# Will this change to a Trainium2 kernel pass its check?

The kernel runs 3 model parts in a row (qformer, siglip, santa) on the 8 cores of one Trainium2 chip. It is written with Tile and Bass and kept as a source tree under src/, which a build step joins into one file. The check builds it, runs it in the instruction-level simulator with the race detector on, and compares the outputs with a reference. The source before the change passes.

## The change

~~~diff
--- a/src/common/exchange.py
+++ b/src/common/exchange.py
@@ -1,22 +1,37 @@
 from concourse import mybir
 from concourse.replica_groups import get_cc_xor_peer_info
+from src.common.arena import F32
 ALL = [list(range(8))]
 POOL, SP = mybir.EngineType.Pool, mybir.EngineType.SP
 class Exchanges:
-    def __init__(self, k, names, shared):
+    def __init__(self, k, names, shared, gated, put):
         self.k = k
-        self.manager = k.tc.collective(replica_groups=ALL, shared_outs=[t[:] for t in shared], sems=len(names))
+        self.manager = k.tc.collective(replica_groups=ALL, shared_outs=[t[:] for t in shared], sems=len(names) + 1)
         self.c = self.manager.__enter__()
-        self.sem = dict(zip(names, self.c.sems))
+        *sems, self.local = self.c.sems
+        self.sem = dict(zip(names, sems))
+        self.gates = {n: put(f"gate_{n}", [1, 2], F32) for n in gated}
+    def _local(self, name):
+        return self.local if name in self.gates else None
+    def _sent(self, inc, sources):
+        self.c.wait_inc(self.local, inc, acquire_for_writing=sources, block_collective=True)
+    def _open(self, name):
+        self.k.nc.gpsimd.memset(self.gates[name][:], 0.0)
     def _send(self, name, got, given, **pattern):
-        inc = self.c.remote_dma_broadcast_einops(got, given, remote_sem=self.sem[name], **pattern)
+        inc = self.c.remote_dma_broadcast_einops(got, given, remote_sem=self.sem[name], local_sem=self._local(name), **pattern)
         self.c.wait_inc(self.sem[name], inc, acquire=[got])
+        if name in self.gates:
+            self._sent(self.k.nc.gpsimd.remote_dma_broadcast_local_sem_inc, [given])
+            self._open(name)
     def scatter_heads(self, name, got, given, rest):
         inc = self.c.remote_dma_broadcast_einops(got[:, 0:8, :], given[:], remote_sem=self.sem[name], rearrange="R p S f -> S p R f")
         for h in range(2):
             out, src = got[64 * h : 64 * h + 64, 8, :], rest[32 * h : 32 * h + 8, :, :]
-            inc += self.c.remote_dma_broadcast_einops(out, src, remote_sem=self.sem[name], rearrange="R p S f -> S (R p) f")
+            local = self._local(name) if h else None
+            inc += self.c.remote_dma_broadcast_einops(out, src, remote_sem=self.sem[name], local_sem=local, rearrange="R p S f -> S (R p) f")
         self.c.wait_inc(self.sem[name], inc, acquire=[got[:]])
+        self._sent(self.k.nc.gpsimd.remote_dma_broadcast_local_sem_inc, [src])
+        self._open(name)
     def gather(self, name, got, given):
         self._send(name, got, given, repeat="R p f -> S p R f")
     def _to(self, arm, rank):
@@ -36,9 +51,14 @@
         for arm in self.k.tc.SwitchCoreId([POOL], n=128):
             rank = arm.logical % 8
             e = rank % 2
+            how = dict(remote_sem=self.sem[name], local_sem=self._local(name))
             for h in (1 - e, e):
-                self.c.remote_dma(got[:, e, :], given[h][:], remote_sem=self.sem[name], **self._to(arm, rank - e + h))
+                self.c.remote_dma(got[:, e, :], given[h][:], **how, **self._to(arm, rank - e + h))
+            if name in self.gates:
+                self._sent(2 * 16, [g[:] for g in given])
         self.c.wait_inc(self.sem[name], 2 * 16, acquire=[got[:]])
+        if name in self.gates:
+            self._open(name)
     def on_first(self, engine):
         for arm in self.k.tc.SwitchCoreId([engine], n=128):
             if not arm.logical % 8:
--- a/src/common/setup.py
+++ b/src/common/setup.py
@@ -10,11 +10,11 @@
             act.dma_start(out=view, in_=source).then_inc(sem, 16)
             s.counted(sem, 16, t)
         ones = s.dve.did(nc.vector.memset(c.ones[:], 1.0))
-        s.dve.did(nc.vector.memset(k.warm.source[:], 1.0))
+        s.hand(c.ones, ones)
+        s.hand(k.warm.source, s.dve.did(nc.vector.memset(k.warm.source[:], 1.0)))
         c.identity(k, s, ones)
-    k.act_pid = act.partition_id()
-    for t, view, source in qformer_load.value_weights(k, p):
-        k.stream.load(t, (view, source), queue=act)
+    qformer_load.norm_vectors(k, k.stack2)
+    more_vectors(k, "vectors2", act, k.stack2)
     with Section(k, "setup") as s:
         k.pid = sp.partition_id()
         for i, (t, view, source) in enumerate(qformer_load.own_weights(k, p)):
@@ -32,8 +32,6 @@
         for stack in (k.stack3, k.stack4):
             s.pool.settle()
             s.pool.did(nc.gpsimd.memset(stack.raw[:], 0.0))
-    qformer_load.norm_vectors(k, k.stack2)
-    more_vectors(k, "vectors2", act, k.stack2)
 def more_vectors(k, name, queue, stack, extra=()):
     parts, sem = [*stack.parts, *[x for _, *xs in extra for x in xs]], k.stream.take()
     with Section(k, name) as s:
--- a/src/common/stream.py
+++ b/src/common/stream.py
@@ -21,6 +21,6 @@
                 queue.keepalive_nop([queue.lower_ap(gate[:])])
             for view, source in pieces:
                 queue.dma_start(out=view, in_=source).then_inc(sem, 16)
-    def after(self, buffer):
-        self.gate = buffer
+    def after(self, name):
+        self.gate = self.k.x.gates[name]
 
--- a/src/qformer/inputs.py
+++ b/src/qformer/inputs.py
@@ -3,13 +3,14 @@
 ALU = mybir.AluOpType
 def turn_x(k, s, p):
     nc = k.nc
-    xT = p.xT[:].rearrange("p j (c i) -> p j c i", i=32)
+    xT, marks = p.xT[:].rearrange("p j (c i) -> p j c i", i=32), []
     for g, (rows, tokens, slots) in enumerate(((96, slice(0, 12), slice(0, 8)), (80, slice(12, 32), slice(0, 4)), (80, slice(12, 32), slice(4, 8)))):
         ps, ins = turn_blocks(k, [p.x_nat[g][:, 128 * j : 128 * j + 128] for j in range(6)], g, rows)
         a = s.pe.did(ins)
-        s.dve.wait(a)
-        a = s.dve.did(nc.vector.tensor_copy(xT[:, :, slots, tokens], ps.rearrange("p j (c i) -> p j c i", c=slots.stop - slots.start)))
-    s.hand(p.xT, a)
+        line, copy = (s.act, nc.scalar.copy) if g == 1 else (s.dve, nc.vector.tensor_copy)
+        line.wait(a)
+        marks.append(line.did(copy(xT[:, :, slots, tokens], ps.rearrange("p j (c i) -> p j c i", c=slots.stop - slots.start))))
+    s.hand(p.xT, *marks)
 def turn_own(k, s, p, bank, vectors):
     ps, ins = turn_blocks(k, [p.x_own[:, 128 * j : 128 * j + 128] for j in range(6)], bank, 32)
     a = s.pe.did(ins)
--- a/src/qformer/layer.py
+++ b/src/qformer/layer.py
@@ -8,7 +8,7 @@
 ALU = mybir.AluOpType
 def self_half(k, p):
     with Section(k, "q_in") as s:
-        warm(k, 5)
+        warm(k, 6)
         inputs.turn_x(k, s, p)
     with Section(k, "q_self") as s:
         work = self_attention.project(k, s, p)
@@ -20,6 +20,7 @@
         inputs.turn_own(k, s, p, 3, k.stack2.turn(k, s, 4))
         memory.keys(k, s, p, 0, 6, turned)
         s.pe.wait(*turned.values())
+        k.stack3.turn(k, s, 2)
     with Section(k, "q_out0") as s:
         ps, a = project(k, s, lambda c: p.w_o[:, c, :], lambda c: p.mix_got[0][:, c, :], 8, 6, 0)
         marks = []
@@ -37,7 +38,6 @@
         for give in p.v_give:
             s.hand(give, (s.act, s.act.n), (s.dve, s.dve.n))
         cross_attention.queries(k, s, p)
-        k.stack3.turn(k, s, 0)
         warm(k, 6)
     k.x.within_pair("v", p.v, p.v_give)
 def cross_half(k, p):
--- a/src/qformer/load.py
+++ b/src/qformer/load.py
@@ -16,9 +16,9 @@
         stack.add("q_" + n, k.ins["qformer_" + n][:], 6)
     for h in range(2):
         stack.add(f"q_b_ck{h}", k.ins["qformer_b_ck"][64 * h : 64 * h + 128], 1)
-    stack.add("q_b_cq", k.ins["qformer_b_cq"][own_columns(k.act_pid)], 1)
     return stack.parts
 def later_vectors(k, stack):
+    stack.add("q_b_cq", k.ins["qformer_b_cq"][own_columns(k.pid)], 1)
     for n in ("b_co", "g_c", "b_c", "b_down", "g_m", "b_m"):
         stack.add("q_" + n, k.ins["qformer_" + n][:], 6)
     stack.add("q_b_up", k.ins["qformer_b_up"][:], 3)
@@ -27,10 +27,8 @@
     return stack.parts
 def own_weights(k, p):
     own = own_columns(k.pid)
-    return [(t, t[:], blocks(k, n)[:, :, own]) for n, t in (("w_k", p.w_k), ("w_q", p.w_q))]
-def value_weights(k, p):
-    own = own_columns(k.act_pid)
-    return [(p.w_v, p.w_v[:], blocks(k, "w_v")[:, :, own]), (p.row_v, p.row_v[:], k.ins["qformer_b_v"][own].unsqueeze(0))]
+    parts = [(t, t[:], blocks(k, n)[:, :, own]) for n, t in (("w_k", p.w_k), ("w_q", p.w_q), ("w_v", p.w_v))]
+    return [*parts, (p.row_v, p.row_v[:], k.ins["qformer_b_v"][own].unsqueeze(0))]
 def first(k, p, st):
     x = k.ins["qformer_x"]
     src = k.ins["qformer_mem"].rearrange("(p t) f -> p t f", t=4)
--- a/src/schedule.py
+++ b/src/schedule.py
@@ -21,6 +21,7 @@
 from src.siglip import residual as siglip_residual
 from src.siglip.pack import pack
 from src.siglip.plan import Plan as SiglipPlan
+GATED = ("mix0", "v", "x1_0", "y_1", "s_x0_1", "s_mix", "s_x1_1", "s_y_1", "t_res", "t_q")
 class Memory:
     def __init__(self, a):
         self.kept = a.region("kept", 25 * 1024)
@@ -38,7 +39,7 @@
         put = m.kept.put
         self.sems = {n: tc.alloc_semaphore("line_" + n) for n in ("pe", "act", "dve", "pool")}
         self.consts, self.norm, self.attn = Consts(self, put), Norm(put), Scratch(put)
-        self.stack, self.stack2, self.stack3, self.stack4 = (Stack(put, f"stack{i}", n) for i, n in enumerate((3, 21, 47, 100)))
+        self.stack, self.stack2, self.stack3, self.stack4 = (Stack(put, f"stack{i}", n) for i, n in enumerate((3, 20, 48, 100)))
         columns = Columns(self.stack, self.stack2, self.stack3, self.stack4)
         self.col, self.wide, self.cols, self.col16 = columns.col, columns.wide, columns.cols, columns.col16
         self.stream, self.warm = Stream(self), Warm(put, BF)
@@ -63,43 +64,44 @@
     with tc.manual_schedule():
         halves = [*p.x, p.y, *s.x, s.y, t.h]
         names = ["k", "v", "mix0", "mix1", "y0", "s_mix", "y1", "t_res", "t_q", "t_mix", "t_y", *[n for h in halves for n in h.names()]]
-        k.x = Exchanges(k, names, [*p.shared(), *s.shared(), *t.shared(), k.y0_all, k.y1_all])
+        shared = [*p.shared(), *s.shared(), *t.shared(), k.y0_all, k.y1_all]
+        k.x = Exchanges(k, names, shared, GATED, m.kept.put)
         setup(k, p)
         qformer_load.first(k, p, st)
         qformer_load.later_vectors(k, k.stack3)
         more_vectors(k, "vectors3", k.nc.sync, k.stack3)
+        qformer.self_half(k, p)
+        st.after("mix0")
+        qformer_load.cross(k, p, st)
         extra = [*siglip_load.vectors(k, k.stack4), *santa_load.vectors(k, t, k.stack4)]
         more_vectors(k, "vectors4", k.nc.sync, k.stack4, extra)
-        qformer.self_half(k, p)
-        st.after(p.mix_got[0])
-        qformer_load.cross(k, p, st)
         qformer.first_out(k, p)
         qformer.cross_queries(k, p)
-        st.after(p.x[0].all[-1])
+        st.after("v")
         qformer_load.late(k, p, st)
         qformer_load.ffn_weights(k, p, st)
         santa_load.loads(k, t, st, ("w_k",))
         siglip_load.out_rest(k, st)
         qformer.cross_half(k, p)
         qformer.second_out(k, p)
-        st.after(p.x[1].all[-1])
+        st.after("x1_0")
         siglip_load.loads(k, s, st)
         qformer.ffn(k, p)
         pack(k, s)
-        st.after(p.y.got[1])
+        st.after("y_1")
         siglip_load.out_weights(k, s, st, slice(0, 4))
         siglip_load.down_rest(k, s, st)
+        between(k, p, s)
+        st.after("s_x0_1")
         siglip_load.up_rest(k, s, st)
-        between(k, p, s)
-        st.after(s.x[0].all[1])
         siglip_load.out_weights(k, s, st, slice(4, 8))
         siglip_load.up_weights(k, s, st)
         siglip.attention(k, s)
         natural(k, "y0_rows", p.y0T, p.y0, 6, (3,))
-        st.after(s.mix_got)
+        st.after("s_mix")
         siglip_load.down_weights(k, s, st)
         siglip.out(k, s)
-        st.after(s.x[1].all[1])
+        st.after("s_x1_1")
         santa_load.cache(k, "k_past", t.k_nat, st)
         for i in range(2):
             santa_load.half(k, st, "w_q", t.w_q, i)
@@ -107,16 +109,16 @@
         send(k, "y0", k.y0_all, p.y0, behind=s.x[1].all[1])
         siglip.ffn(k, s)
         santa.turn_keys(k, t)
-        st.after(s.y.got[1])
+        st.after("s_y_1")
         santa_load.cache(k, "v_past", t.v_nat, st)
         last(k, s, t)
-        st.after(t.h.all[1])
+        st.after("t_res")
         santa_load.half(k, st, "w_o", t.w_o, 0)
         santa.new_tokens(k, t)
         natural(k, "y1_rows", s.y1T, s.y1, 9, (6, 7))
         send(k, "y1", k.y1_all, s.y1)
         santa.queries_half(k, t)
-        st.after(t.q_got)
+        st.after("t_q")
         santa_load.half(k, st, "w_o", t.w_o, 1)
         for _ in k.x.on_first(SP):
             store(k, k.outs[0], k.y0_all)
~~~

## Review

The diff moves k.stack3.turn(k, s, ...) from cross_queries with bank 0 to the section after memory.keys with bank 2, and moves q_b_cq from stack2 to stack3. Which lines define the stacks and turn them, and which code reads act_pid, k.pid or q_b_cq?

~~~text
$ grep -rnE 'stack[234]?\b|\.turn\(|turn_blocks|act_pid|k\.pid|q_b_cq|class (Stack|Columns)' src
src/schedule.py:41:        self.stack, self.stack2, self.stack3, self.stack4 = (Stack(put, f"stack{i}", n) for i, n in enumerate((3, 21, 47, 100)))
src/schedule.py:42:        columns = Columns(self.stack, self.stack2, self.stack3, self.stack4)
src/schedule.py:69:        qformer_load.later_vectors(k, k.stack3)
src/schedule.py:70:        more_vectors(k, "vectors3", k.nc.sync, k.stack3)
src/schedule.py:71:        extra = [*siglip_load.vectors(k, k.stack4), *santa_load.vectors(k, t, k.stack4)]
src/schedule.py:72:        more_vectors(k, "vectors4", k.nc.sync, k.stack4, extra)
src/common/turn.py:2:def turn_blocks(k, views, bank, rows):
src/common/setup.py:15:    k.act_pid = act.partition_id()
src/common/setup.py:19:        k.pid = sp.partition_id()
src/common/setup.py:26:                for view, source in qformer_load.own_vectors(k, p, k.stack, half):
src/common/setup.py:28:                s.counted(sem, 16 * len(k.stack.parts), k.stack.raw)
src/common/setup.py:32:        for stack in (k.stack3, k.stack4):
src/common/setup.py:34:            s.pool.did(nc.gpsimd.memset(stack.raw[:], 0.0))
src/common/setup.py:35:    qformer_load.norm_vectors(k, k.stack2)
src/common/setup.py:36:    more_vectors(k, "vectors2", act, k.stack2)
src/common/setup.py:37:def more_vectors(k, name, queue, stack, extra=()):
src/common/setup.py:38:    parts, sem = [*stack.parts, *[x for _, *xs in extra for x in xs]], k.stream.take()
src/common/setup.py:42:        s.counted(sem, 16 * len(parts), stack.raw, *[t for t, *_ in extra])
src/common/vectors.py:2:class Stack:
src/common/vectors.py:28:class Columns:
src/qformer/self_attention.py:15:    turned = k.stack.turn(k, s, 7)
src/qformer/layer.py:15:        self_attention.run(k, s, p, work, lambda s: memory.turn(k, s, p, range(0, 1)))
src/qformer/layer.py:19:        turned = memory.turn(k, s, p, range(1, 6))
src/qformer/layer.py:20:        inputs.turn_own(k, s, p, 3, k.stack2.turn(k, s, 4))
src/qformer/layer.py:40:        k.stack3.turn(k, s, 0)
src/qformer/layer.py:64:        k.stack4.turn(k, s, 5)
src/qformer/inputs.py:2:from src.common.turn import turn_blocks
src/qformer/inputs.py:8:        ps, ins = turn_blocks(k, [p.x_nat[g][:, 128 * j : 128 * j + 128] for j in range(6)], g, rows)
src/qformer/inputs.py:14:    ps, ins = turn_blocks(k, [p.x_own[:, 128 * j : 128 * j + 128] for j in range(6)], bank, 32)
src/qformer/memory.py:3:from src.common.turn import turn_blocks
src/qformer/memory.py:15:        ps, ins = turn_blocks(k, views, TURN[g % len(TURN)], 128)
src/qformer/load.py:8:def own_vectors(k, p, stack, half):
src/qformer/load.py:9:    own = own_columns(k.pid)
src/qformer/load.py:11:        stack.add("q_" + name, k.ins["qformer_" + name][own], 1)
src/qformer/load.py:12:    stack.add("mask", half[k.pid, :], 1)
src/qformer/load.py:13:    return stack.parts
src/qformer/load.py:14:def norm_vectors(k, stack):
src/qformer/load.py:16:        stack.add("q_" + n, k.ins["qformer_" + n][:], 6)
src/qformer/load.py:18:        stack.add(f"q_b_ck{h}", k.ins["qformer_b_ck"][64 * h : 64 * h + 128], 1)
src/qformer/load.py:19:    stack.add("q_b_cq", k.ins["qformer_b_cq"][own_columns(k.act_pid)], 1)
(66 lines in all)
~~~

The grep showed stack3 and stack4 cleared by gpsimd in setup.py:32-34 and stack2 turned in layer.py:20, with turn_blocks banks named in memory.py:15 and in inputs.py:8 and 14. From the diff's setup.py hunks: where are c.ones, warm.source and stack2.raw written, what does more_vectors wait for, and does any memset of stack2 precede or follow the moved load?

~~~text
$ cat -n src/common/setup.py | sed -n '1,50p'
1	from src.common.lines import Section
2	from src.qformer import heads
3	from src.qformer import load as qformer_load
4	def setup(k, p):
5	    nc, c, act, sp, take = k.nc, k.consts, k.nc.scalar, k.nc.sync, k.stream.take
6	    half = c.masks(nc)
7	    with Section(k, "tokens") as s:
8	        for t, (view, source) in zip(p.x_nat, qformer_load.tokens(k, p)):
9	            sem = take()
10	            act.dma_start(out=view, in_=source).then_inc(sem, 16)
11	            s.counted(sem, 16, t)
12	        ones = s.dve.did(nc.vector.memset(c.ones[:], 1.0))
13	        s.dve.did(nc.vector.memset(k.warm.source[:], 1.0))
14	        c.identity(k, s, ones)
15	    k.act_pid = act.partition_id()
16	    for t, view, source in qformer_load.value_weights(k, p):
17	        k.stream.load(t, (view, source), queue=act)
18	    with Section(k, "setup") as s:
19	        k.pid = sp.partition_id()
20	        for i, (t, view, source) in enumerate(qformer_load.own_weights(k, p)):
21	            sem = take()
22	            sp.dma_start(out=view, in_=source).then_inc(sem, 16)
23	            s.counted(sem, 16, t)
24	            if i == 1:
25	                sem = take()
26	                for view, source in qformer_load.own_vectors(k, p, k.stack, half):
27	                    sp.dma_start(out=view, in_=source).then_inc(sem, 16)
28	                s.counted(sem, 16 * len(k.stack.parts), k.stack.raw)
29	        act.preload_act_table_set("natural_log_exp_and_others")
30	        c.fill(k, s)
31	        heads.zeros(k, s, p)
32	        for stack in (k.stack3, k.stack4):
33	            s.pool.settle()
34	            s.pool.did(nc.gpsimd.memset(stack.raw[:], 0.0))
35	    qformer_load.norm_vectors(k, k.stack2)
36	    more_vectors(k, "vectors2", act, k.stack2)
37	def more_vectors(k, name, queue, stack, extra=()):
38	    parts, sem = [*stack.parts, *[x for _, *xs in extra for x in xs]], k.stream.take()
39	    with Section(k, name) as s:
40	        for view, source in parts:
41	            queue.dma_start(out=view, in_=source).then_inc(sem, 16)
42	        s.counted(sem, 16 * len(parts), stack.raw, *[t for t, *_ in extra])
~~~

The stacks grep named class Stack at vectors.py:2 and class Columns at vectors.py:28. Which PSUM bank and SBUF tiles does Stack.turn use, which engines write and read them, what does it wait for, and how are the turned columns found by name?

~~~text
$ cat -n src/common/vectors.py | sed -n '1,60p'
1	from src.common.arena import BF, F32
2	class Stack:
3	    def __init__(self, put, name, rows, dtype=BF):
4	        self.rows, self.used, self.at, self.parts = rows, 0, {}, []
5	        self.raw = put(name + "_raw", [rows, 128], dtype)
6	        self.cols, self.cols16 = put(name + "_cols", [128, rows], F32), put(name + "_cols16", [128, rows], BF)
7	    def add(self, name, src, rows, width=128, start=0, spread=None):
8	        if name not in self.at:
9	            n = 4 if spread else rows
10	            self.at[name] = (self.used, n)
11	            self.used += n
12	        first, step = spread or (0, 1)
13	        r0 = self.at[name][0] + first
14	        assert self.used <= self.rows, name
15	        out = self.raw[r0 : r0 + step * (rows - 1) + 1 : step, start : start + width]
16	        self.parts.append((out, src.rearrange("(r w) -> r w", w=width)))
17	    def reserve(self, name, n):
18	        self.at[name] = (self.used, n)
19	        self.used += n
20	        assert self.used <= self.rows, name
21	        return self.raw[self.used - n : self.used, :]
22	    def turn(self, k, s, bank):
23	        ps = k.arena.bank(bank, BF)[:, 0 : self.rows]
24	        a = s.pe.did(k.nc.tensor.transpose(ps, self.raw[:], k.consts.ident[0 : self.rows, 0 : self.rows]))
25	        s.dve.wait(a)
26	        s.dve.did(k.nc.vector.tensor_copy(self.cols16[:], ps))
27	        return s.dve.did(k.nc.vector.tensor_copy(self.cols[:], ps))
28	class Columns:
29	    def __init__(self, *stacks):
30	        self.stacks = stacks
31	    def find(self, name):
32	        return next((st.cols, *st.at[name]) for st in self.stacks if name in st.at)
33	    def cols(self, name, at, n):
34	        cols, c, _ = self.find(name)
35	        return cols[:, c + at : c + at + n]
36	    def col16(self, name, i):
37	        return next(st.cols16[:, st.at[name][0] + i : st.at[name][0] + i + 1] for st in self.stacks if name in st.at)
38	    def col(self, name, i=0, parts=128, start=0):
39	        cols, c, _ = self.find(name)
40	        return cols[start : start + parts, c + i : c + i + 1]
41	    def wide(self, name, width, lo=0, hi=None):
42	        cols, c, rows = self.find(name)
43	        hi = rows if hi is None else hi
44	        return cols[:, c + lo : c + hi].unsqueeze(2).broadcast_to([128, hi - lo, width])
~~~

Stack.turn writes PSUM bank `bank` with the PE at vectors.py:24, and the DVE reads it after line 25. The earlier grep placed memory.turn's banks at memory.py:15. Which banks do memory.turn and memory.keys use, which engines empty them, and what does the PE wait for there?

~~~text
$ cat -n src/qformer/memory.py | sed -n '1,60p'
1	from concourse import mybir
2	from src.common.matmul import chain
3	from src.common.turn import turn_blocks
4	from src.qformer.plan import KEYS, TURN, VALUES
5	ALU = mybir.AluOpType
6	ACT = mybir.ActivationFunctionType
7	def turn(k, s, p, groups):
8	    freed = {}
9	    for g in groups:
10	        lo, hi = 2 * g, min(2 * g + 2, 11)
11	        nat, first = (p.mem_nat[0], 0) if hi <= 6 else (p.mem_nat[1], 6)
12	        if g - len(TURN) in freed:
13	            s.pe.wait(freed[g - len(TURN)])
14	        views = [nat[:, t, 128 * (j - first) : 128 * (j - first) + 128] for j in range(lo, hi) for t in range(4)]
15	        ps, ins = turn_blocks(k, views, TURN[g % len(TURN)], 128)
16	        a = s.pe.did(ins)
17	        line, copy = (s.act, k.nc.scalar.copy) if g in (1, 3) else (s.dve, k.nc.vector.tensor_copy)
18	        line.wait(a)
19	        freed[g] = line.did(copy(p.memT[:, lo:hi, :].rearrange("p j (t r) -> p (j t) r", r=128), ps))
20	        if g + len(TURN) not in groups:
21	            s.hand(TURN[g % len(TURN)], freed[g])
22	    return freed
23	def keys(k, s, p, lo, hi, turned={}):
24	    for i in range(lo, hi):
25	        j, h = divmod(i, 2)
26	        if i % 4 == 0 and i // 4 in turned:
27	            s.pe.wait(turned[i // 4])
28	        ins = k.nc.tensor.matmul(k.arena.bank(KEYS[h]), lhsT=p.w_ck[:, j, 64 * h : 64 * h + 128], rhs=p.memT[:, j, :], start=j == 0, stop=j == 10)
29	    return s.pe.did(ins)
30	def keys_out(k, s, p, h, ready):
31	    ps, bias, give = k.arena.bank(KEYS[h]), k.col(f"q_b_ck{h}"), p.k_give[h]
32	    line = (s.act, s.dve)[h]
33	    line.wait(ready)
34	    if h:
35	        a = line.did(k.nc.vector.tensor_scalar(give[:], ps, bias, None, ALU.add))
36	    else:
37	        a = line.did(k.nc.scalar.activation(give[:], ps, ACT.Identity, bias=bias))
38	    s.hand(KEYS[h], a)
39	    s.hand(give, a)
40	def values(k, s, p, banks):
41	    nc = k.nc
42	    for b in banks:
43	        bank = VALUES[b]
44	        ps = k.arena.bank(bank)[:, 0:384].rearrange("p (t c) -> p t c", c=192)
45	        for t in range(2):
46	            at = 128 * (2 * b + t)
47	            ins = chain(nc, ps[:, t, :], [(p.memT[:, j, at : at + 128], p.w_cv[:, j, :]) for j in range(11)])
48	        a = s.pe.did(ins)
49	        line, copy = (s.dve, nc.vector.tensor_copy) if b else (s.act, nc.scalar.copy)
50	        line.wait(a)
51	        for h in range(2):
52	            out = p.v_give[h][:, 256 * b : 256 * b + 256].rearrange("p (t c) -> p t c", c=128)
53	            a = line.did(copy(out, ps[:, :, 64 * h : 64 * h + 128]))
54	        s.hand(bank, a)
~~~

The class Section is imported in setup.py:1 from src.common.lines. How do did, wait, hand, counted and settle work?

~~~text
$ cat -n src/common/lines.py | sed -n '1,80p'
1	import re
2	class Line:
3	    def __init__(self, engine, sem):
4	        self.engine, self.sem, self.n = engine, sem, 0
5	    def did(self, ins):
6	        ins.then_inc(self.sem, 1)
7	        self.n += 1
8	        return self, self.n
9	    def wait(self, *marks):
10	        for line, n in marks:
11	            self.engine.wait_ge(line.sem, n)
12	    def touch(self, *places):
13	        for place in places:
14	            first = [slice(0, 1)] * (len(place.shape) - 1) + [slice(0, 2)]
15	            self.did(self.engine.memzero(place[tuple(first)]))
16	        self.settle()
17	    def settle(self):
18	        if self.n:
19	            self.engine.wait_ge(self.sem, self.n)
20	class Section:
21	    def __init__(self, k, name):
22	        self.k, self.name, self.done, self.handed = k, name, {}, set()
23	        nc = k.nc
24	        engines = {"pe": nc.tensor, "act": nc.scalar, "dve": nc.vector, "pool": nc.gpsimd}
25	        self.pe, self.act, self.dve, self.pool = (Line(e, k.sems[n]) for n, e in engines.items())
26	        self.lines = self.pe, self.act, self.dve, self.pool
27	    def hand(self, tensor, *marks):
28	        tensor = self.k.arena.psum[tensor] if isinstance(tensor, int) else tensor
29	        for line, n in marks:
30	            self.done.setdefault((line.sem, n), []).append(tensor[:])
31	        self.handed.add(tensor.name)
32	    def counted(self, sem, total, *tensors):
33	        self.done[(sem, total)] = [t[:] for t in tensors]
34	        self.handed.update(t.name for t in tensors)
35	    def __enter__(self):
36	        self.guard = self.k.tc.tile_critical(name=self.name, done=self.done)
37	        self.guard.__enter__()
38	        return self
39	    def __exit__(self, kind, value, trace):
40	        if kind is None:
41	            tensors = self.k.arena.tensors
42	            for line in self.lines:
43	                if not line.n:
44	                    continue
45	                body = " ".join(str(i) for i in self.k.nc.cur_bb.bb.instructions if str(i.engine) == str(line.engine.engine))
46	                named = dict.fromkeys(re.findall(r"sym_ap\(([^)]*)\)", body))
47	                rest = [tensors[n][:] for n in named if n in tensors and n not in self.handed]
48	                self.done.setdefault((line.sem, line.n), []).extend(rest)
49	        return self.guard.__exit__(kind, value, trace)
~~~

The diff changes layer.py at the q_in warm count, at the turn_own section and in cross_queries, and the stacks grep gave layer.py:15, 19, 20, 40 and 64. Which sections, banks and waits stand between the moved stack3.turn and the projection in q_out0?

~~~text
$ cat -n src/qformer/layer.py | sed -n '1,75p'
1	from concourse import mybir
2	from src.common.ffn import down, up
3	from src.common.lines import Section
4	from src.common.out_proj import project
5	from src.common.warm import warm
6	from src.qformer import cross_attention, inputs, memory, residual, self_attention
7	from src.qformer.config import FF_BLOCKS
8	ALU = mybir.AluOpType
9	def self_half(k, p):
10	    with Section(k, "q_in") as s:
11	        warm(k, 5)
12	        inputs.turn_x(k, s, p)
13	    with Section(k, "q_self") as s:
14	        work = self_attention.project(k, s, p)
15	        self_attention.run(k, s, p, work, lambda s: memory.turn(k, s, p, range(0, 1)))
16	    k.x.scatter("mix0", p.mix_got[0][:], p.mix_give[:])
17	def first_out(k, p):
18	    with Section(k, "q_keys") as s:
19	        turned = memory.turn(k, s, p, range(1, 6))
20	        inputs.turn_own(k, s, p, 3, k.stack2.turn(k, s, 4))
21	        memory.keys(k, s, p, 0, 6, turned)
22	        s.pe.wait(*turned.values())
23	    with Section(k, "q_out0") as s:
24	        ps, a = project(k, s, lambda c: p.w_o[:, c, :], lambda c: p.mix_got[0][:, c, :], 8, 6, 0)
25	        marks = []
26	        fill = [lambda s: memory.keys(k, s, p, 6, 9), lambda s: memory.keys(k, s, p, 9, 12)]
27	        fill += [lambda s: marks.append(memory.keys(k, s, p, 12, 22)), lambda s: memory.keys_out(k, s, p, 1, marks[0])]
28	        residual.close(k, s, p, ps, (a,), ("q_g_a", "q_b_a", None), fill)
29	        memory.keys_out(k, s, p, 0, marks[0])
30	    p.x[0].send(k)
31	    k.x.within_pair("k", p.kT, p.k_give)
32	def cross_queries(k, p):
33	    with Section(k, "q_cross_q") as s:
34	        memory.values(k, s, p, (0,))
35	        cross_attention.query_bias(k, s, p)
36	        memory.values(k, s, p, (1,))
37	        for give in p.v_give:
38	            s.hand(give, (s.act, s.act.n), (s.dve, s.dve.n))
39	        cross_attention.queries(k, s, p)
40	        k.stack3.turn(k, s, 0)
41	        warm(k, 6)
42	    k.x.within_pair("v", p.v, p.v_give)
43	def cross_half(k, p):
44	    with Section(k, "q_cross") as s:
45	        s.act.touch(k.attn.pT, k.attn.recip)
46	        s.dve.touch(k.attn.diag, k.attn.maxes, p.mix_give)
47	        cross_attention.run(k, s, p)
48	        warm(k, 7)
49	    k.x.scatter("mix1", p.mix_got[1][:], p.mix_give[:])
50	def second_out(k, p):
51	    with Section(k, "q_out1") as s:
52	        s.dve.wait(p.b_co.make(k, s, lambda c, j: p.w_co[:, c, 128 * j : 128 * j + 128], 8, "q_b_cv", [(0, 6, 128, "q_b_co", 0)], 3))
53	        s.dve.did(k.nc.vector.tensor_tensor(p.xb[:], p.xb[:], p.b_co.wide(6, 32), ALU.add))
54	        s.dve.settle()
55	        ps, a = project(k, s, lambda c: p.w_co[:, c, :], lambda c: p.mix_got[1][:, c, :], 8, 6, 0)
56	        residual.close(k, s, p, ps, (a,), ("q_g_c", "q_b_c", "q_b_down"), [lambda s: warm(k, 2), lambda s: warm(k, 3)])
57	        p.b_up.make(k, s, lambda j, m: p.w_up[:, j, 128 * m : 128 * m + 128], 6, "q_b_c", [(0, 3, 128, "q_b_up", 0)], 4)
58	        warm(k, 18)
59	        k.nc.scalar.preload_act_table_set("gelu_apprx_tanh_and_others")
60	    p.x[1].send(k)
61	def ffn(k, p):
62	    with Section(k, "q_ffn") as s:
63	        marks = up(k, s, p.w_up, p.x[1], FF_BLOCKS, p.b_up.col, p.hid, (0, 1, 2))
64	        k.stack4.turn(k, s, 5)
65	        down(k, s, p.w_down, p.hid, marks, p.y, 0, FF_BLOCKS, (3, 4))
66	    p.y.send(k, 0)
67	    with Section(k, "q_down") as s:
68	        down(k, s, p.w_down, p.hid, [], p.y, 1, FF_BLOCKS, (6,))
69	        k.nc.scalar.preload_act_table_set("natural_log_exp_and_others")
70	        warm(k, 16)
71	    p.y.send(k, 1)
72	def close(k, s, p):
73	    s.dve.touch(k.norm.near, p.r, p.y0T)
74	    ps, a = p.y.fold(k, s, 0)
75	    fill = [lambda s: warm(k, 2), lambda s: warm(k, 3), lambda s: warm(k, 4)]
~~~

Four hazards arise: bank 2, handed over early at memory.py:21 if TURN holds it (the later stack3.turn read gets no new mark), local semaphore counts across sends, gate reads against memsets, and semaphore sequence on the loads. Which banks do TURN, KEYS and VALUES hold?

~~~text
$ grep -rnE '^(TURN|KEYS|VALUES|[A-Z_, ]+ ?)= ?.*[0-9]|bank\(|\bbank\b.*=|psum|project\(|def (warm|add|ordered|wide_bank|query_bias)|SUMS|ROWS?\b' src/qformer
src/qformer/self_attention.py:9:def project(k, s, p):
src/qformer/self_attention.py:11:    kps, qps = a.bank(3)[:, 0:256], a.bank(4)[:, 0:256]
src/qformer/self_attention.py:12:    vps = a.bank(6)[:, 0:256].rearrange("p (t c) -> p t c", c=128)
src/qformer/config.py:1:EPS = 1e-5
src/qformer/config.py:2:SCALE = 0.125
src/qformer/config.py:3:FF_BLOCKS = (128, 128, 128)
src/qformer/layer.py:14:        work = self_attention.project(k, s, p)
src/qformer/layer.py:24:        ps, a = project(k, s, lambda c: p.w_o[:, c, :], lambda c: p.mix_got[0][:, c, :], 8, 6, 0)
src/qformer/layer.py:55:        ps, a = project(k, s, lambda c: p.w_co[:, c, :], lambda c: p.mix_got[1][:, c, :], 8, 6, 0)
src/qformer/plan.py:5:SELF = Rings(rows=(0, 1), shifted=(2, 3), sums=(5,), outputs=(4,))
src/qformer/plan.py:6:CROSS = Rings(rows=(0, 1), shifted=(2, 3), sums=(5,), outputs=(4, 6))
src/qformer/plan.py:7:TURN = (7, 0, 1, 2)
src/qformer/plan.py:8:KEYS, VALUES = (6, 5), (4, 1)
src/qformer/plan.py:9:CUTS = (0, 6)
src/qformer/memory.py:28:        ins = k.nc.tensor.matmul(k.arena.bank(KEYS[h]), lhsT=p.w_ck[:, j, 64 * h : 64 * h + 128], rhs=p.memT[:, j, :], start=j == 0, stop=j == 10)
src/qformer/memory.py:31:    ps, bias, give = k.arena.bank(KEYS[h]), k.col(f"q_b_ck{h}"), p.k_give[h]
src/qformer/memory.py:43:        bank = VALUES[b]
src/qformer/memory.py:44:        ps = k.arena.bank(bank)[:, 0:384].rearrange("p (t c) -> p t c", c=192)
src/qformer/cross_attention.py:6:def query_bias(k, s, p):
src/qformer/cross_attention.py:12:    ps = k.arena.bank(3)[:, 0:256]
~~~

plan.py:7 gives TURN = (7, 0, 1, 2): group 3 uses bank 2, handed at freed[3] by ACT, so the stack3.turn DVE reads carry no mark for it. Next the diff's exchange.py hunk: where does the library define local_sem, acquire_for_writing, block_collective and remote_dma_broadcast_local_sem_inc?

~~~text
$ grep -rnE 'local_sem_inc|acquire_for_writing|block_collective|def (wait_inc|remote_dma\b|remote_dma_broadcast_einops|remote_dma_broadcast)' lib/concourse
(library or docs, not printed)
~~~

tile.py:607-806 holds the collective's local_sem rules and wait_inc, while open_sends.py:656 is part of a message that asks for a wait executed by Pool. Since the diff puts one wait inside SwitchCoreId arms and one semaphore behind the sends of ten gated exchanges, what do these rules require of counts, sources, slots and where the wait stands?

~~~text
$ cat -n lib/concourse/tile.py | sed -n '620,699p'
(library or docs, not printed)
~~~

For a send with local_sem the rules ask that its increment and sources be announced in the arm that issued it, and that Pool run a wait covering the slot's sends ahead of the following REBASE; the diff's _sent calls have that form. Bank 2 stays open, because freed[3] frees it before stack3.turn's two DVE reads. Which banks do the shared helpers (warm, project) write, and which exchange names and arena limits stand in src/common?

~~~text
$ grep -rnE 'bank|def names|k\.x\.|def put|class (Region|Arena|Half)|assert|raise|_rank|free|def warm' src/common
src/common/turn.py:2:def turn_blocks(k, views, bank, rows):
src/common/turn.py:4:    assert n * rows <= 1024
src/common/turn.py:5:    ps = k.arena.bank(bank, BF)[:, 0 : n * rows].rearrange("p (j r) -> p j r", r=rows)
src/common/turn.py:9:def turn_back(k, views, bank, cols):
src/common/turn.py:11:    assert n <= 8
src/common/turn.py:12:    ps = k.arena.bank(bank, BF)[0:cols, 0 : 128 * n]
src/common/norm.py:16:def layer_norm(k, s, x, ready, own, twice, width, eps, gain, bank, cuts, emit, fill=()):
src/common/norm.py:23:    mean, var = (k.arena.bank(b)[:, 0:width] for b in (bank, bank + 1))
src/common/norm.py:50:    s.hand(bank, centered)
src/common/norm.py:51:    s.hand(bank + 1, a)
src/common/halves.py:9:    def names(self):
src/common/halves.py:21:            k.x.gather(n, got[:], given[:].rearrange("p j t -> p (j t)"))
src/common/halves.py:26:    def names(self):
src/common/halves.py:29:        k.x.scatter(self.names()[i], self.got[i][:], self.give[i][:])
src/common/halves.py:30:    def fold(self, k, s, bank):
src/common/halves.py:31:        ps = k.arena.bank(bank)[:, 0 : 32 * self.cuts[-1]]
src/common/warm.py:5:def warm(k, n):
src/common/warm.py:7:        k.nc.tensor.matmul(k.arena.bank(BANK), lhsT=k.consts.ones[:], rhs=k.warm.source[:], start=True, stop=True)
src/common/arena.py:6:class Arena:
src/common/arena.py:12:        self.psum = [nc.alloc_psum_tensor(f"bank{i}", [128, 512], F32) for i in range(8)]
src/common/arena.py:19:        assert end <= SLAB, f"{name} ends at {end}, past the slab"
src/common/arena.py:26:        assert self.top <= SLAB, f"{name} ends at {self.top}"
src/common/arena.py:28:    def bank(self, i, dtype=F32):
src/common/arena.py:31:class Region:
src/common/arena.py:34:    def put(self, name, shape, dtype):
src/common/arena.py:36:        assert self.top <= self.start + self.size, f"{name} ends at {self.top - self.start} of {self.size} in {self.name}"
src/common/rows_out.py:4:def natural(k, name, srcT, nat, n, banks):
src/common/rows_out.py:8:            ps, ins = turn_back(k, [srcT[:, b + j, :] for j in range(m)], banks[i], 32)
src/common/rows_out.py:15:    k.x.to_first(name, rows[:, :], [early, late], behind)
src/common/vectors.py:14:        assert self.used <= self.rows, name
src/common/vectors.py:20:        assert self.used <= self.rows, name
src/common/vectors.py:22:    def turn(self, k, s, bank):
src/common/vectors.py:23:        ps = k.arena.bank(bank, BF)[:, 0 : self.rows]
src/common/ffn.py:5:def up(k, s, w, x, blocks, bias, hid, banks):
src/common/ffn.py:7:    ps = [k.arena.bank(banks[m])[0:n, 0:256] for m, n in enumerate(blocks)]
src/common/ffn.py:17:                s.hand(banks[m], marks[-1])
src/common/ffn.py:20:def down(k, s, w, hid, ready, y, i, blocks, banks):
src/common/ffn.py:27:        ps = k.arena.bank(banks[turn])[:, 0 : 256 * n]
src/common/ffn.py:38:        s.hand(banks[turn], marks[-1])
src/common/out_proj.py:4:def project(k, s, rows, mix, n_in, nb, bank):
(58 lines in all)
~~~

norm.py:23 takes views of banks `bank` and bank+1, so q_out0 may reach bank 2 if its caller passes 1 or 2, and Region.put asserts a size. The diff's _open fails for a name outside GATED. Which bank do layer_norm callers give, which names reach scatter_heads and within_pair, and do other lines read act_pid or fill kept?

~~~text
$ grep -rnE 'layer_norm\(|scatter_heads|within_pair|act_pid|x\.scatter|kept|Gathered\(|Halves\(|Sums\(|value_weights|class .*:$|^BANK|self\.[xyh] = |\.x\.sem' src
src/schedule.py:24:class Memory:
src/schedule.py:26:        self.kept = a.region("kept", 25 * 1024)
src/schedule.py:33:class State:
src/schedule.py:38:        put = m.kept.put
src/schedule.py:58:    k.x.scatter("t_res", t.res_got[:], t.res_give[:].rearrange("p (s f) -> p s f", s=8))
src/common/norm.py:6:class Norm:
src/common/norm.py:16:def layer_norm(k, s, x, ready, own, twice, width, eps, gain, bank, cuts, emit, fill=()):
src/common/halves.py:4:class Gathered:
src/common/halves.py:22:class Scattered:
src/common/halves.py:29:        k.x.scatter(self.names()[i], self.got[i][:], self.give[i][:])
src/common/warm.py:1:BANK = 7
src/common/warm.py:2:class Warm:
src/common/arena.py:6:class Arena:
src/common/arena.py:31:class Region:
src/common/lines.py:2:class Line:
src/common/lines.py:20:class Section:
src/common/stream.py:7:class Stream:
src/common/setup.py:15:    k.act_pid = act.partition_id()
src/common/setup.py:16:    for t, view, source in qformer_load.value_weights(k, p):
src/common/consts.py:5:class Consts:
src/common/vectors.py:2:class Stack:
src/common/vectors.py:28:class Columns:
src/common/exchange.py:5:class Exchanges:
src/common/exchange.py:14:    def scatter_heads(self, name, got, given, rest):
src/common/exchange.py:35:    def within_pair(self, name, got, given):
src/common/attend.py:7:class Rings:
src/common/attend.py:95:class Scratch:
src/common/carry.py:5:class Carried:
src/qformer/layer.py:16:    k.x.scatter("mix0", p.mix_got[0][:], p.mix_give[:])
src/qformer/layer.py:31:    k.x.within_pair("k", p.kT, p.k_give)
src/qformer/layer.py:42:    k.x.within_pair("v", p.v, p.v_give)
src/qformer/layer.py:49:    k.x.scatter("mix1", p.mix_got[1][:], p.mix_give[:])
src/qformer/plan.py:10:class Plan:
src/qformer/plan.py:21:        p = m.kept.put
src/qformer/plan.py:41:        x0 = Gathered(p, "x0", CUTS, 32)
src/qformer/plan.py:42:        self.x = [x0, Gathered(p, "x1", CUTS, 32, x0.give)]
src/qformer/plan.py:44:        self.y = Scattered(p, "y", (0, 4, 6))
src/qformer/load.py:19:    stack.add("q_b_cq", k.ins["qformer_b_cq"][own_columns(k.act_pid)], 1)
src/qformer/load.py:31:def value_weights(k, p):
src/qformer/load.py:32:    own = own_columns(k.act_pid)
(55 lines in all)
~~~

The grep showed mix0, mix1 and t_res scatters and the k and v within_pair calls, stopped before the layer_norm and scatter_heads callers, and showed no kept total. lines.py:27-36 passes hand marks to tile_critical. What does the library say of done: is an access after the mark refused, and where do the next section's waits stand?

~~~text
$ grep -rnE '``done|done=|done\b.*(must|refus|raise|entry|every|after|last|earlier|later|mark)|def tile_critical|tile_critical.*(wait|entry|access)' lib/concourse/tile.py
(library or docs, not printed)
~~~

The grep gave no rule on done marks: two unrelated hits, tile.py:2281 and 2653, so refusal and the place of entry waits stay unread. Bank 2 may have a second cover in memT, which is not handed. Left open are the kept total, the layer_norm bank in q_out0, the scatter_heads callers and readers of act_pid below src/qformer/load.py. Does the changed kernel pass its check?

## Verdict

1. The change moves stack3.turn into q_keys on bank 2, moves q_b_cq to stack3, sends w_v through SP, gives one xT copy to ACT, and gates SP loads on memsets that follow completed sends.
2. Bank 2 weighs most. TURN (plan.py:7) gives group 3 bank 2, and memory.py:21 hands it at the ACT mark freed[3], before the two DVE reads at vectors.py:26-27. Inside q_keys, the PE wait at layer.py:22 covers the ACT read before the new transpose. Outward, lines.py:46-48 leave memT, copied by DVE for groups 2, 4 and 5, at the final DVE count, which follows those reads. PE reads memT in q_out0 (layer.py:26), so its wait likely orders later bank 2 writes. Entry placement was not read.
3. Local counts: tile.py:643-658 asks, for a send with local_sem, that its increment and sources be announced in the arm that issued it, and that Pool run a wait covering the slot's sends ahead of the following REBASE. _sent announces them with a wait that Pool executes, in the arms of within_pair too.
4. mix_give is rewritten at layer.py:46; the mix0 wait names it as source.
5. xT is handed with all three copy marks. The q_b_cq column goes with stack3, turned before q_cross_q.
6. Open: the total of kept with ten gates, callers of scatter_heads, act_pid readers outside the printed lines, gate order against arena reuse. They are weighed as likely harmless.

Forecast: passes.

## The check

~~~text
tile_stack_qformer_siglip_santa.py: 45 modules, 1604 lines
Relative error of output 0 in the simulator: 3.470e-03
Relative error of output 1 in the simulator: 4.524e-03
Relative error of output 2 in the simulator: 5.281e-03
1 passed
~~~

## What the pass rests on

The check passed, though a pass does not name what covers bank 2. Within q_keys, the PE wait on turned.values() in layer.py stands just before stack3.turn on bank 2. Does inputs.turn_own, which runs earlier in that section, make the PE wait for ACT's group 3 copy by another path?

~~~text
$ cat -n src/qformer/inputs.py | sed -n '1,40p'
1	from concourse import mybir
2	from src.common.turn import turn_blocks
3	ALU = mybir.AluOpType
4	def turn_x(k, s, p):
5	    nc = k.nc
6	    xT, marks = p.xT[:].rearrange("p j (c i) -> p j c i", i=32), []
7	    for g, (rows, tokens, slots) in enumerate(((96, slice(0, 12), slice(0, 8)), (80, slice(12, 32), slice(0, 4)), (80, slice(12, 32), slice(4, 8)))):
8	        ps, ins = turn_blocks(k, [p.x_nat[g][:, 128 * j : 128 * j + 128] for j in range(6)], g, rows)
9	        a = s.pe.did(ins)
10	        line, copy = (s.act, nc.scalar.copy) if g == 1 else (s.dve, nc.vector.tensor_copy)
11	        line.wait(a)
12	        marks.append(line.did(copy(xT[:, :, slots, tokens], ps.rearrange("p j (c i) -> p j c i", c=slots.stop - slots.start))))
13	    s.hand(p.xT, *marks)
14	def turn_own(k, s, p, bank, vectors):
15	    ps, ins = turn_blocks(k, [p.x_own[:, 128 * j : 128 * j + 128] for j in range(6)], bank, 32)
16	    a = s.pe.did(ins)
17	    s.dve.wait(a, vectors)
18	    return s.dve.did(k.nc.vector.tensor_tensor(p.xb[:], ps, k.wide("q_b_o", 32), ALU.add))
~~~

inputs.py:14-18 make only the DVE wait, so no line there brings ACT's group 3 copy to the PE. In memory.py, group 5 waits for freed[1] and keys for turned[1], both ACT's first copy. Without the PE wait before stack3.turn, does the check report a race on bank 2?

In q_keys, PE waits for all values of turned just before stack3.turn writes bank 2. TURN gives group 3 that bank, and ACT copies it into memT under mark freed[3], its second mark in the section. The other PE waits read there, memory.py:13 for group 5 and memory.py:27 for keys, reach ACT's first mark. Without the wait, nothing read orders PE's transpose of stack3 behind ACT's read of bank 2, so the kernel should fail with a data race.

~~~diff
--- a/src/qformer/layer.py
+++ b/src/qformer/layer.py
@@ -19,7 +19,6 @@
         turned = memory.turn(k, s, p, range(1, 6))
         inputs.turn_own(k, s, p, 3, k.stack2.turn(k, s, 4))
         memory.keys(k, s, p, 0, 6, turned)
-        s.pe.wait(*turned.values())
         k.stack3.turn(k, s, 2)
     with Section(k, "q_out0") as s:
         ps, a = project(k, s, lambda c: p.w_o[:, c, :], lambda c: p.mix_got[0][:, c, :], 8, 6, 0)
~~~

The build should succeed, and the race detector should then report a RaceCondition on bank 2 between the PE transpose in Stack.turn and ACT's copy of group 3 in memory.turn.

~~~text
tile_stack_qformer_siglip_santa.py: 45 modules, 1603 lines
E   concourse.bass_interp.WorkerRaceCondition: Worker process crashed during simulation: 1 (exit code 1), 2 (exit code 1), 3 (exit code 1), 4 (exit code 1), 5 (exit code 1), 6 (exit code 1), 7 (exit code 1), 8 (exit code 1)
E   Worker 1 raised bass_rust.PsumBankConflict: PSUM bank conflict (core 0): PE WRITE(bank2) and the earlier Activation READ(bank2) both use PSUM bank 2, partitions 0-31, and nothing orders them: the earlier instruction is Activation instruction #24 and engine PE is only synchronized with Activation instructions through #23. Two engines may not access one 2048-byte PSUM bank within the same 32-partition quadrant at the same time, reads included and whether or not their bytes overlap (here partitions 0-127 on Activation and 0-127 on PE): the bank is one single-ported RAM per partition and the hardware does not arbitrate. On trn2 the NEFF runs to completion and NRT reports TRAINIUM_NC_ERROR_TYPE_PSUM_COLLISION (NRT_EXEC_COMPLETED_WITH_ERR, code 1004), a colliding read can return corrupted data and a colliding Activation or DVE write is mostly dropped; measured for every pairing of a PE write, an Activation read or write and a DVE read or write in one block, clean across quadrants and across banks. Order the two with a semaphore wait, or put them on different banks. (neuron-cc's schedul
E   Prior Instruction I-581 : ACT TensorCopy wait:S[line_pe]>=24 out=[dt.bfloat16@timed_kernel/memT_131_set+3072:[[5632, 128], [1, 1024]]] in=[dt.bfloat16@bank2_set:[[1024, 128], [1, 1024]]]  update:S[line_act]++1 layer=timed_kernel
E   Current Instruction I-619 :  PE Matmult wait:S[ring2]>=176 out=[dt.bfloat16@bank2_set:[[1024, 128], [1, 48]]] in=[dt.bfloat16@timed_kernel/ident_95_set:[[128, 48], [1, 48]], dt.bfloat16@timed_kernel/stack2_raw_112_set:[[128, 48], [1, 128]]] start_tensor_calc=True stop_tensor_calc=True is_transpose=True tile_size=(64, 128) tile_position=(0, 0)  update:S[line_pe]++1 layer=timed_kernel
E   Prior READ AP: PhysicalAccessPattern(ap=[[1024, 128], [1, 1024]], offset=0, dtype=dt.bfloat16, dynamic_ap_info=None, memref='bank2', memsetref='bank2_set', shape_register=None, bass_ap=None)
E   Current WRITE AP: PhysicalAccessPattern(ap=[[1024, 128], [1, 48]], offset=0, dtype=dt.bfloat16, dynamic_ap_info=None, memref='bank2', memsetref='bank2_set', shape_register=None, bass_ap=None)
E   Prior Instruction Traceback:
E     File "test_sim_stack_qformer_siglip_santa.py", line 1161, in test_tile_stack_qformer_siglip_santa
E       _rtest()
E     File "test_sim_stack_qformer_siglip_santa.py", line 867, in test_tile_stack_qformer_siglip_santa
E       _ret = tile_stack_qformer_siglip_santa_kernel(tc, ins, outs)
E     File "src/main.py:14, in tile_stack_qformer_siglip_santa_kernel
E       schedule__run(tc, ins, outs)
E     File "src/schedule.py:78, in schedule__run
E       qformer_layer__first_out(k, p)
E     File "src/qformer/layer.py:19, in qformer_layer__first_out
E       turned = qformer_memory__turn(k, s, p, range(1, 6))
E     File "src/qformer/memory.py:19, in qformer_memory__turn
E       freed[g] = line.did(copy(p.memT[:, lo:hi, :].rearrange("p j (t r) -> p (j t) r", r=128), ps))
E   Current Instruction Traceback:
E     File "test_sim_stack_qformer_siglip_santa.py", line 1161, in test_tile_stack_qformer_siglip_santa
E       _rtest()
E     File "test_sim_stack_qformer_siglip_santa.py", line 867, in test_tile_stack_qformer_siglip_santa
E       _ret = tile_stack_qformer_siglip_santa_kernel(tc, ins, outs)
E     File "src/main.py:14, in tile_stack_qformer_siglip_santa_kernel
E       schedule__run(tc, ins, outs)
E     File "src/schedule.py:78, in schedule__run
E       qformer_layer__first_out(k, p)
E     File "src/qformer/layer.py:22, in qformer_layer__first_out
E       k.stack3.turn(k, s, 2)
E     File "src/common/vectors.py:24, in turn
E       a = s.pe.did(k.nc.tensor.transpose(ps, self.raw[:], k.consts.ident[0 : self.rows, 0 : self.rows]))
E   (The other workers' errors are in this exception's `raised`, and on stderr.)
1 failed
~~~

## Why

In q_keys, the PE wait on turned.values() in src/qformer/layer.py covers freed[3], the mark of ACT's group 3 copy from bank 2 to memT, before stack3.turn writes that bank. With this wait removed, the check ended in WorkerRaceCondition: worker 1 raised PsumBankConflict between that copy and the PE transpose, with PE synchronized with ACT through instruction 23, while the copy was 24. The runs do not isolate what orders later bank 2 writes behind the two DVE reads in src/common/vectors.py, nor do they isolate the local semaphore counts or the gates. In the versions that passed, each PE rewrite in q_keys of a bank from which ACT had copied in that section followed a PE wait covering that copy's mark; the version without this cover for bank 2 failed.

Read before the verdict: src/common/setup.py:1-50, src/common/vectors.py:1-60, src/qformer/memory.py:1-60, src/common/lines.py:1-80, src/qformer/layer.py:1-75, lib/concourse/tile.py:620-699.
